# Will this change to a Trainium2 kernel pass its check?

The kernel runs 3 model parts in a row (vith, minicpm2, bitnet) on the 8 cores of one Trainium2 chip. It is written with Tile and Bass and kept as a source tree under src/, which a build step joins into one file. The check builds it, runs it in the instruction-level simulator with the race detector on, and compares the outputs with a reference. The source before the change passes.

## The change

~~~diff
--- a/src/common/down.py
+++ b/src/common/down.py
@@ -1,8 +1,15 @@
-from src.common.dims import CORES, P
+from src.common.dims import BF16, CORES, P
 from src.common.matmul import accumulate, accumulate_last, fold
 PAIR = 2
-def partial(k, cfg, hid, w, w_tile, part):
-    nc, tokens = k.nc, hid.shape[2]
+def plan(arena, cfg, g, first, last):
+    arena.buf(f"{cfg.name}_hid{g.name}", (cfg.FF_P, cfg.FF_TILES - 1, g.tokens), BF16, first, last)
+    arena.buf(f"{cfg.name}_last{g.name}", (cfg.FF_P, g.tokens), BF16, first, last)
+def hidden(k, cfg, g, f):
+    last = f == cfg.FF_TILES - 1
+    return k.buf(f"{cfg.name}_last{g.name}")[:] if last else k.buf(f"{cfg.name}_hid{g.name}")[:, f, :]
+def partial(k, cfg, g, w, w_tile, part):
+    nc, tokens, hid = k.nc, g.tokens, [hidden(k, cfg, g, f) for f in range(cfg.FF_TILES)]
+    tiles = (*(k.buf(f"{cfg.name}_{n}{g.name}") for n in ("hid", "last")), w_tile, part)
     for a in range(0, cfg.TILES, PAIR):
         bank, acc = k.banks.whole("mm", (P, PAIR, tokens))
         out = part[:, :, a : a + PAIR, :].rearrange("p s m t -> p m s t")
@@ -11,13 +18,13 @@
             groups = []
             for m in range(PAIR):
                 cols = slice((a + m) * P, (a + m + 1) * P)
-                groups.append((acc[:, m, :], [(w[: cfg.FF_P, f, cols], hid[: cfg.FF_P, f, :]) for f in range(cfg.FF_TILES)]))
+                groups.append((acc[:, m, :], [(w[: cfg.FF_P, f, cols], hid[f]) for f in range(cfg.FF_TILES)]))
             if not a:
                 return accumulate_last(nc, groups)
             return [accumulate(nc, *g) for g in groups][-1]
         def move(on_dve):
             return nc.vector.tensor_copy(out, moved) if on_dve else nc.scalar.copy(out, moved)
-        k.pipeline.step("down", (bank, hid, w_tile, part), fill, move)
+        k.pipeline.step("down", (bank, *tiles), fill, move)
         yield
 def folded(k, recv):
     tiles, mine = recv.shape[2], recv.shape[3]
--- a/src/common/order.py
+++ b/src/common/order.py
@@ -1,8 +1,4 @@
-from concourse import mybir
-SYNC = mybir.DependencyInfo(mybir.DependencyClass.Sync, mybir.DependencyReason.DATA)
 def gpsimd_behind(k, value):
     touched = k.scratch((1, 1), value.dtype, "touched", 1)
     k.nc.gpsimd.tensor_copy(touched[:], value[:1, :1])
-def sync_behind(k, inst):
-    k.tc.add_manual_dep(k.nc.sync.nop().ins, inst.ins.name, SYNC, reason="loads behind it")
 
--- a/src/common/stream.py
+++ b/src/common/stream.py
@@ -1,7 +1,5 @@
 from dataclasses import dataclass
-from itertools import groupby
 from src.common.dims import P, size
-from src.common.order import sync_behind
 RING = 8
 FULL = (RING, 512 * 1024)
 WINDOW = (6, 160 * 1024)
@@ -17,43 +15,46 @@
         self.k, self.n, self.at = k, 0, 0
         self.depth, self.piece = FULL
         self.sems = [k.tc.alloc_semaphore(f"stream{i}") for i in range(RING)]
-        self.todo, self.begun = [], []
-    def later(self, *loads):
+        self.gate, self.open = k.tc.alloc_semaphore("gate"), 0
+        self.todo, self.sizes, self.left = [], None, 0
+    def later(self, kbs, *loads):
         self.depth, self.piece = WINDOW
-        self.todo += loads
-    def window(self, kb, behind=None):
-        sync_behind(self.k, behind or self.k.nc.tensor.nop())
-        taken, left = [], kb * 1024
-        while left > 0 and (self.begun or self.todo):
-            if not self.begun:
-                self.todo.pop(0)()
-            piece = self.begun.pop(0)
-            taken.append(piece)
-            left -= total(piece[1][0])
-        for _, group in groupby(taken, key=lambda piece: piece[0].name):
-            group = list(group)
-            self._section(group[0][0], [piece for _, piece in group])
-    def windows(self, *kbs):
-        for kb in kbs:
-            self.window(kb)
+        self.todo, self.sizes, self.next = list(loads), [kb * 1024 for kb in kbs], 0
+        self.left = self.sizes[0]
+    def window(self, n=1):
+        for _ in range(n):
+            with self.k.tc.tile_critical(name=f"window{self.open}", done={}):
+                self.k.nc.tensor.nop().then_inc(self.gate, 1)
+            self.open += 1
+        while self.todo and self.next < self.open:
+            self.todo.pop(0)()
+    def windows(self, times):
+        for _ in range(times):
+            self.window()
             yield
     def fill(self, tile, copies):
-        pieces = [p for dst, src in copies for p in split(dst, src, self.piece)]
-        if self.todo or self.begun or (self.depth, self.piece) == WINDOW:
-            self.begun += [(tile, p) for p in pieces]
-        else:
-            self._section(tile, pieces)
-    def _section(self, tile, pieces):
-        sync, self.n = self.k.nc.sync, self.n + 1
+        pieces = [(self._window_of(d), d, s) for dst, src in copies for d, s in split(dst, src, self.piece)]
+        sync, self.n, opened = self.k.nc.sync, self.n + 1, 0
         sems = [self.sems[(self.at + i) % self.depth] for i in range(min(self.depth, len(pieces)))]
         self.at += len(pieces)
         done = {(s, 16 * len(range(j, len(pieces), self.depth))): [tile[:]] for j, s in enumerate(sems)}
         with self.k.tc.tile_critical(name=f"load{self.n}", done=done):
-            for i, (dst, src) in enumerate(pieces):
+            for i, (window, dst, src) in enumerate(pieces):
                 sem, turn = sems[i % self.depth], i // self.depth
                 if turn:
                     sync.wait_ge(sem, 16 * turn)
+                if window > opened:
+                    sync.wait_ge(self.gate, window)
+                    opened = window
                 sync.dma_start(out=dst, in_=src).then_inc(sem, 16)
+    def _window_of(self, dst):
+        if self.sizes is None:
+            return 0
+        while self.left <= 0 and self.next + 1 < len(self.sizes):
+            self.next += 1
+            self.left += self.sizes[self.next]
+        self.left -= total(dst)
+        return self.next + 1
     def issue(self, loads):
         for buf in dict.fromkeys(load.buf for load in loads):
             tile, copies = self.k.buf(buf), []
--- a/src/minicpm2/ffn.py
+++ b/src/minicpm2/ffn.py
@@ -5,7 +5,7 @@
 from src.common.matmul import accumulate
 from src.minicpm2.config import C as c
 def up(k, g):
-    nc, h, hid, w = k.nc, box(k, f"{g.name}0", CORES, c.TILES, g.mine), k.buf(f"m_hid{g.name}"), k.buf("m_wgu")
+    nc, h, w = k.nc, box(k, f"{g.name}0", CORES, c.TILES, g.mine), k.buf("m_wgu")
     both = k.scratch((P, g.tokens), F32, "norm_both", 2)
     for f in range(c.FF_TILES):
         cols = slice(f * c.FF_P, (f + 1) * c.FF_P)
@@ -22,11 +22,11 @@
         nc.vector.scalar_tensor_tensor(s, t, 1.0, s, ALU.add, ALU.mult)
         yield
         accumulate(nc, rise, [(w[:, 1, m, cols], by_owner(h, m)) for m in range(c.TILES)])
-        nc.vector.tensor_mul(hid[:, f, :], s, rise)
+        nc.vector.tensor_mul(down.hidden(k, c, g, f), s, rise)
         yield
 def run(k, g):
     yield from up(k, g)
-    yield from down.partial(k, c, k.buf(f"m_hid{g.name}"), k.buf("m_wdown"), k.buf("m_wdown"), k.buf("m_part"))
+    yield from down.partial(k, c, g, k.buf("m_wdown"), k.buf("m_wdown"), k.buf("m_part"))
 def send(k, g):
     scatter_tiles(k, arrived(k, g), k.buf("m_part")[:])
 def arrived(k, g):
--- a/src/minicpm2/plan.py
+++ b/src/minicpm2/plan.py
@@ -1,3 +1,4 @@
+from src.common import down
 from src.common.dims import BF16, CHUNKS, CORES, F32, P
 from src.common.groups import GROUPS
 from src.common.stream import Load
@@ -37,7 +38,7 @@
         a.buf(f"m_mixT{g.name}", (P, c.TILES, n), BF16, out, out)
         a.buf(f"m_x1{g.name}", (P, c.TILES, n), F32, out, leave)
         a.buf(f"m_h2{g.name}", (P, c.TILES, n), BF16, out, ffn)
-        a.buf(f"m_hid{g.name}", (c.FF_P, c.FF_TILES, g.tokens), BF16, *{"A": ("m_ffnA", "m_ffnA"), "B": ("m_ffnB2", "b_out")}[g.name])
+        down.plan(a, c, g, *{"A": ("m_ffnA", "m_ffnA"), "B": ("m_ffnB2", "b_out")}[g.name])
         a.buf(f"m_y{g.name}", (P, c.TILES, n), BF16, leave, "b_ffn")
         a.buf(f"m_rows{g.name}", (n, c.D + (1024 if g is GROUPS[0] else 0)), BF16, leave, "b_ffn")
 def load_out(k, stream, half):
--- a/src/schedule.py
+++ b/src/schedule.py
@@ -75,18 +75,24 @@
     run(weave(v_qkv.run(k, A), *spread(v_norm_in.turn(k, B, 0), 3, count=3)))
     small = chain(*(call(v_norm_in.turn_own_rows, k, g) for g in (A, B)), m_rope.make(k), call(b_rope.make, k))
     run(weave(v_qkv.run(k, B), *spread(small, 2)))
+WINDOWS = [
+    900, *[430] * 7,
+    *[350] * 3, *[300] * 4,
+    *[350] * 4, *[350] * 5, *[400] * 7,
+    500, 400, 400, 400, 700, 700, *[400] * 4, *[400] * 6, 0,
+]
 def load_later(k, stream):
     issue = lambda loads: lambda: stream.issue(loads)
     out = lambda half: lambda: m_plan.load_out(k, stream, half)
-    stream.later(out(0), out(1), lambda: m_plan.load_hidden(k, stream), issue(m_plan.DOWN_LOADS), issue(b_plan.LOADS[:3]))
-    stream.later(lambda: b_cache.load_values(k, stream), issue(b_plan.LOADS[3:4]), issue(b_plan.LOADS[4:5]))
-    stream.later(issue(b_plan.LOADS[5:]), lambda: b_plan.load_down(k, stream))
+    hidden, values, down = (lambda f=f: f(k, stream) for f in (m_plan.load_hidden, b_cache.load_values, b_plan.load_down))
+    first, b = (out(0), out(1), hidden, issue(m_plan.DOWN_LOADS)), b_plan.LOADS
+    stream.later(WINDOWS, *first, issue(b[:3]), values, issue(b[3:4]), issue(b[4:5]), issue(b[5:]), down)
 def vith_middle(k, stream):
     b_cache.load_keys(k, stream)
     stream.issue(m_plan.LOADS)
     load_later(k, stream)
     run(v_attention.run(k))
-    stream.window(800, k.wire.sent)
+    stream.window()
     run(v_out_proj.project(k, A))
     run(weave(v_out_proj.normalize(k, A), *spread(v_out_proj.project(k, B), 1)))
     k.keys = b_cache.turn_keys(k)
@@ -95,25 +101,25 @@
     keep_warm(k, 2)
 def vith_to_minicpm2(k, stream):
     scale = m_qkv.scale_weights(k)
-    run(weave(v_ffn.run(k, A), *spread(stream.windows(*[400] * 7), 2), *spread(scale, 1, times=6, count=2)))
+    run(weave(v_ffn.run(k, A), *spread(stream.windows(7), 2), *spread(scale, 1, times=6, count=2)))
     first = chain(call(v_handover.finish, k, A), m_norm_in.run(k, A))
     run(weave(v_ffn.run(k, B), (5, first, 2), (6, first, 1), (7, first, 0)))
     run(k.keys)
-    run(weave(m_qkv.heads(k, A), *spread(stream.windows(300, 300, 300), 3)))
+    run(weave(m_qkv.heads(k, A), *spread(stream.windows(3), 3)))
     v_handover.finish(k, B)
     second = m_norm_in.run(k, B)
     run(limit(second, 1))
-    loads = stream.windows(250, 250, 250, 250)
+    loads = stream.windows(4)
     run(weave(m_attention.run(k, A), (1, second, 1), (2, second, 0), *spread(loads, 4)))
 def minicpm2(k, stream):
     project, norms = m_out_proj.project(k, A), m_out_proj.normalize(k, A)
-    project = weave(project, *spread(stream.windows(350, 350, 350, 350), 1))
+    project = weave(project, *spread(stream.windows(4), 1))
     run(weave(m_qkv.heads(k, B), (2, chain(project, limit(norms, 1)), 0), (3, norms, 1), (4, norms, 0)))
     ffn = m_ffn.run(k, A)
-    run(weave(m_attention.run(k, B), *spread(ffn, 3), *spread(stream.windows(*[350] * 5), 4)))
-    run(weave(ffn, *spread(stream.windows(*[400] * 7), 1)))
+    run(weave(m_attention.run(k, B), *spread(ffn, 3), *spread(stream.windows(5), 4)))
+    run(weave(ffn, *spread(stream.windows(7), 1)))
     m_ffn.send(k, A)
-    run(weave(m_out_proj.project(k, B), *spread(b_qkv.scale_weights(k), 1, times=4, count=5)))
+    run(m_out_proj.project(k, B))
     rows = chain(*(v_handover.turn_rows(k, g) for g in (A, B)))
     run(weave(m_out_proj.normalize(k, B), *spread(rows, 1, times=2, count=2)))
     run(b_norm_in.run(k))
@@ -122,26 +128,26 @@
     run(m_handover.turn_rows(k, A))
     b_norm_in.send_rows(k)
     v_handover.send_rows(k)
-    run(limit(ffn, 1), stream.windows(500))
+    run(b_qkv.scale_weights(k), limit(ffn, 1), stream.windows(1))
     b_norm_in.in_order(k)
     b_qkv.run(k)
     b_qkv.send(k)
-    run(weave(limit(ffn, 3), *spread(stream.windows(400, 400, 400), 1)))
+    run(weave(limit(ffn, 3), *spread(stream.windows(3), 1)))
     b_attention.turn_heads(k)
     gpsimd_behind(k, k.buf("b_cols")[:, 0, :])
     m_handover.send_rows(k, A)
-    run(weave(b_attention.attend(k), *spread(stream.windows(700, 700), 1)))
+    run(weave(b_attention.attend(k), *spread(stream.windows(2), 1)))
     b_attention.send(k)
     v_handover.store(k)
     m_handover.store(k, A)
-    run(weave(limit(ffn, 4), *spread(stream.windows(*[400] * 4), 1)))
+    run(weave(limit(ffn, 4), *spread(stream.windows(4), 1)))
     b_out_proj.project(k)
     b_out_proj.send(k)
-    run(weave(ffn, *spread(stream.windows(*[400] * 6), 1)))
+    run(weave(ffn, *spread(stream.windows(6), 1)))
     m_ffn.send(k, B)
 def bitnet(k, stream):
     b_out_proj.turn(k)
-    run(stream.windows(10**5))
+    run(stream.windows(1))
     b_out_proj.inverse_rms(k)
     b_ffn.up(k)
     b_ffn.send(k)
--- a/src/vith/ffn.py
+++ b/src/vith/ffn.py
@@ -14,7 +14,7 @@
         accumulate(nc, acc[:, f : f + 1], [(w[:, i, f * P : (f + 1) * P], b[:, i : i + 1]) for i in range(c.TILES)])
     nc.vector.tensor_add(k.buf("v_bup")[:], acc, vectors.cols(k, "vith_b_up"))
 def up(k, g):
-    nc, h, hid = k.nc, box(k, f"{g.name}0", CORES, c.TILES, g.mine), k.buf(f"v_hid{g.name}")
+    nc, h = k.nc, box(k, f"{g.name}0", CORES, c.TILES, g.mine)
     w_up = plan.w_up(k)
     for f in range(c.FF_TILES):
         acc = k.bank("mm", (P, g.tokens))
@@ -24,11 +24,11 @@
             r = norms.rows_of(k, g)
         scaled = k.scratch((P, g.tokens), F32, "p", 3)
         nc.vector.tensor_mul(scaled[:], acc, r)
-        nc.scalar.activation(hid[:, f, :], scaled[:], ACT.Gelu_apprx_tanh, bias=k.buf("v_bup")[:, f : f + 1])
+        nc.scalar.activation(down.hidden(k, c, g, f), scaled[:], ACT.Gelu_apprx_tanh, bias=k.buf("v_bup")[:, f : f + 1])
         yield
 def run(k, g):
     part = k.buf("v_part")
     yield from up(k, g)
-    yield from down.partial(k, c, k.buf(f"v_hid{g.name}"), plan.w_down(k), k.buf("v_hidden"), part)
+    yield from down.partial(k, c, g, plan.w_down(k), k.buf("v_hidden"), part)
     scatter_tiles(k, box(k, f"{g.name}1", CORES, c.TILES, g.mine), part[:])
 
--- a/src/vith/plan.py
+++ b/src/vith/plan.py
@@ -1,3 +1,4 @@
+from src.common import down
 from src.common.dims import BF16, CHUNKS, CORES, F32, P
 from src.common.groups import GROUPS
 from src.common.stream import Load
@@ -48,7 +49,7 @@
         a.buf(f"v_mixT{g.name}", (P, c.TILES, n), BF16, "v_out", "v_out")
         a.buf(f"v_x1{g.name}", (P, c.TILES, n), F32, "v_out", after)
         a.buf(f"v_h2{g.name}", (P, c.TILES, n), BF16, "v_out", ffn)
-        a.buf(f"v_hid{g.name}", (P, c.FF_TILES, g.tokens), BF16, ffn, ffn)
+        down.plan(a, c, g, ffn, ffn)
         a.buf(f"v_rows{g.name}", (n, c.D), BF16, "m_ffnA2", "m_ffnB2")
 def w_up(k):
     return k.buf("v_hidden")[:, 0, :].rearrange("p (k n) -> p k n", k=c.TILES)
~~~

## Review

The diff replaces SYNC dependencies for weight loads with a gate semaphore counted by window, and moves scale_weights of b_qkv in src/schedule.py. Which steps stand before and after each stream window?

~~~text
$ cat -n src/schedule.py | sed -n '60,139p'
60	    v_plan.load_hidden(k, stream)
61	    consts.make(k)
62	    v_norm_in.load_own_rows(k, pid)
63	    stats = [v_norm_in.statistics(k, t) for t in A.range]
64	    for t, (low, r) in zip(A.range, stats):
65	        v_norm_in.apply(k, t, low, r)
66	    stats = [v_norm_in.statistics(k, t) for t in B.range[:1]]
67	    keep_warm(k, 12)
68	    v_norm_in.prepare(k)
69	    run(v_norm_in.turn(k, A, 1))
70	    stats += [v_norm_in.statistics(k, t) for t in B.range[1:]]
71	    for t, (low, r) in zip(B.range, stats):
72	        v_norm_in.apply(k, t, low, r)
73	    vectors.turn(k)
74	    v_qkv.prepare(k)
75	    run(weave(v_qkv.run(k, A), *spread(v_norm_in.turn(k, B, 0), 3, count=3)))
76	    small = chain(*(call(v_norm_in.turn_own_rows, k, g) for g in (A, B)), m_rope.make(k), call(b_rope.make, k))
77	    run(weave(v_qkv.run(k, B), *spread(small, 2)))
78	def load_later(k, stream):
79	    issue = lambda loads: lambda: stream.issue(loads)
80	    out = lambda half: lambda: m_plan.load_out(k, stream, half)
81	    stream.later(out(0), out(1), lambda: m_plan.load_hidden(k, stream), issue(m_plan.DOWN_LOADS), issue(b_plan.LOADS[:3]))
82	    stream.later(lambda: b_cache.load_values(k, stream), issue(b_plan.LOADS[3:4]), issue(b_plan.LOADS[4:5]))
83	    stream.later(issue(b_plan.LOADS[5:]), lambda: b_plan.load_down(k, stream))
84	def vith_middle(k, stream):
85	    b_cache.load_keys(k, stream)
86	    stream.issue(m_plan.LOADS)
87	    load_later(k, stream)
88	    run(v_attention.run(k))
89	    stream.window(800, k.wire.sent)
90	    run(v_out_proj.project(k, A))
91	    run(weave(v_out_proj.normalize(k, A), *spread(v_out_proj.project(k, B), 1)))
92	    k.keys = b_cache.turn_keys(k)
93	    fill = chain(call(v_ffn.fold_bias, k), limit(k.keys, 5))
94	    run(weave(v_out_proj.normalize(k, B), *spread(fill, 1, times=3, count=2)))
95	    keep_warm(k, 2)
96	def vith_to_minicpm2(k, stream):
97	    scale = m_qkv.scale_weights(k)
98	    run(weave(v_ffn.run(k, A), *spread(stream.windows(*[400] * 7), 2), *spread(scale, 1, times=6, count=2)))
99	    first = chain(call(v_handover.finish, k, A), m_norm_in.run(k, A))
100	    run(weave(v_ffn.run(k, B), (5, first, 2), (6, first, 1), (7, first, 0)))
101	    run(k.keys)
102	    run(weave(m_qkv.heads(k, A), *spread(stream.windows(300, 300, 300), 3)))
103	    v_handover.finish(k, B)
104	    second = m_norm_in.run(k, B)
105	    run(limit(second, 1))
106	    loads = stream.windows(250, 250, 250, 250)
107	    run(weave(m_attention.run(k, A), (1, second, 1), (2, second, 0), *spread(loads, 4)))
108	def minicpm2(k, stream):
109	    project, norms = m_out_proj.project(k, A), m_out_proj.normalize(k, A)
110	    project = weave(project, *spread(stream.windows(350, 350, 350, 350), 1))
111	    run(weave(m_qkv.heads(k, B), (2, chain(project, limit(norms, 1)), 0), (3, norms, 1), (4, norms, 0)))
112	    ffn = m_ffn.run(k, A)
113	    run(weave(m_attention.run(k, B), *spread(ffn, 3), *spread(stream.windows(*[350] * 5), 4)))
114	    run(weave(ffn, *spread(stream.windows(*[400] * 7), 1)))
115	    m_ffn.send(k, A)
116	    run(weave(m_out_proj.project(k, B), *spread(b_qkv.scale_weights(k), 1, times=4, count=5)))
117	    rows = chain(*(v_handover.turn_rows(k, g) for g in (A, B)))
118	    run(weave(m_out_proj.normalize(k, B), *spread(rows, 1, times=2, count=2)))
119	    run(b_norm_in.run(k))
120	def minicpm2_to_bitnet(k, stream):
121	    ffn = m_ffn.run(k, B)
122	    run(m_handover.turn_rows(k, A))
123	    b_norm_in.send_rows(k)
124	    v_handover.send_rows(k)
125	    run(limit(ffn, 1), stream.windows(500))
126	    b_norm_in.in_order(k)
127	    b_qkv.run(k)
128	    b_qkv.send(k)
129	    run(weave(limit(ffn, 3), *spread(stream.windows(400, 400, 400), 1)))
130	    b_attention.turn_heads(k)
131	    gpsimd_behind(k, k.buf("b_cols")[:, 0, :])
132	    m_handover.send_rows(k, A)
133	    run(weave(b_attention.attend(k), *spread(stream.windows(700, 700), 1)))
134	    b_attention.send(k)
135	    v_handover.store(k)
136	    m_handover.store(k, A)
137	    run(weave(limit(ffn, 4), *spread(stream.windows(*[400] * 4), 1)))
138	    b_out_proj.project(k)
139	    b_out_proj.send(k)
~~~

The printed lines list the call sites: 48 windows, from 1+7+3+4+4+5+7+1+3+2+4+6 in lines 89-139 and the diff, plus 1 in bitnet, equal to the 48 entries of WINDOWS; what separates loads from old readers was not shown. The diff edits src/common/stream.py: how do issue and split treat tiles and pieces?

~~~text
$ cat -n src/common/stream.py | sed -n '1,80p'
1	from dataclasses import dataclass
2	from itertools import groupby
3	from src.common.dims import P, size
4	from src.common.order import sync_behind
5	RING = 8
6	FULL = (RING, 512 * 1024)
7	WINDOW = (6, 160 * 1024)
8	@dataclass
9	class Load:
10	    buf: str
11	    src: str
12	    layout: str = "(k p) n -> p k n"
13	    p: int = P
14	    cols: tuple = ()
15	class Stream:
16	    def __init__(self, k):
17	        self.k, self.n, self.at = k, 0, 0
18	        self.depth, self.piece = FULL
19	        self.sems = [k.tc.alloc_semaphore(f"stream{i}") for i in range(RING)]
20	        self.todo, self.begun = [], []
21	    def later(self, *loads):
22	        self.depth, self.piece = WINDOW
23	        self.todo += loads
24	    def window(self, kb, behind=None):
25	        sync_behind(self.k, behind or self.k.nc.tensor.nop())
26	        taken, left = [], kb * 1024
27	        while left > 0 and (self.begun or self.todo):
28	            if not self.begun:
29	                self.todo.pop(0)()
30	            piece = self.begun.pop(0)
31	            taken.append(piece)
32	            left -= total(piece[1][0])
33	        for _, group in groupby(taken, key=lambda piece: piece[0].name):
34	            group = list(group)
35	            self._section(group[0][0], [piece for _, piece in group])
36	    def windows(self, *kbs):
37	        for kb in kbs:
38	            self.window(kb)
39	            yield
40	    def fill(self, tile, copies):
41	        pieces = [p for dst, src in copies for p in split(dst, src, self.piece)]
42	        if self.todo or self.begun or (self.depth, self.piece) == WINDOW:
43	            self.begun += [(tile, p) for p in pieces]
44	        else:
45	            self._section(tile, pieces)
46	    def _section(self, tile, pieces):
47	        sync, self.n = self.k.nc.sync, self.n + 1
48	        sems = [self.sems[(self.at + i) % self.depth] for i in range(min(self.depth, len(pieces)))]
49	        self.at += len(pieces)
50	        done = {(s, 16 * len(range(j, len(pieces), self.depth))): [tile[:]] for j, s in enumerate(sems)}
51	        with self.k.tc.tile_critical(name=f"load{self.n}", done=done):
52	            for i, (dst, src) in enumerate(pieces):
53	                sem, turn = sems[i % self.depth], i // self.depth
54	                if turn:
55	                    sync.wait_ge(sem, 16 * turn)
56	                sync.dma_start(out=dst, in_=src).then_inc(sem, 16)
57	    def issue(self, loads):
58	        for buf in dict.fromkeys(load.buf for load in loads):
59	            tile, copies = self.k.buf(buf), []
60	            for load in (x for x in loads if x.buf == buf):
61	                src = self.k.ins[load.src].rearrange(load.layout, p=load.p)
62	                a, b = load.cols or (0, src.shape[2])
63	                copies.append((tile[: load.p, :, a:b], src))
64	            self.fill(tile, copies)
65	def total(v):
66	    n = size(v.dtype)
67	    for d in v.shape:
68	        n *= d
69	    return n
70	def split(dst, src, most):
71	    k, n = dst.shape[1], -(-total(dst) // most)
72	    step = max(1, k // n)
73	    whole = [(dst[:, i : min(i + step, k)], src[:, i : min(i + step, k)]) for i in range(0, k, step)]
74	    parts = -(-n // k)
75	    if parts == 1 or len(dst.shape) != 3:
76	        return whole
77	    wide = -(-dst.shape[2] // parts)
78	    return [(d[:, :, a : a + wide], s[:, :, a : a + wide]) for d, s in whole for a in range(0, dst.shape[2], wide)]
79	def burst(k, name, tile, copies, engine):
80	    sem = k.tc.alloc_semaphore(name)
~~~

The diff calls arena.buf, k.buf, tile_critical and the sync queue, and a gated load holds the sync queue until later windows. Which lines of src/ define phases and buffer release, and which use nc.sync or a critical section?

~~~text
$ grep -rnE 'sync\.|tile_critical|def buf|def phase|\.phase\(|\.enter\(|release|def weave|def spread|def limit|def load_|wait_ge|def step|PHASES|class ' src
src/main.py:13:    arena = Arena(schedule.PHASES)
src/main.py:14:    consts.plan(arena, schedule.PHASES[0], schedule.PHASES[-1])
src/main.py:15:    vectors.plan(arena, schedule.PHASES[0], schedule.PHASES[-1])
src/main.py:17:    exchange.plan(arena, schedule.PHASES[0], schedule.PHASES[-1])
src/minicpm2/plan.py:16:PHASES = {"A": ("v_ffnB", "m_qkvA", "m_qkvB", "m_ffnA", "m_ffnB"), "B": ("m_qkvA", "m_qkvB", "m_ffnA2", "b_attn", "b_out")}
src/minicpm2/plan.py:33:        n, (arrive, attn, out, ffn, leave) = g.mine, PHASES[g.name]
src/minicpm2/plan.py:43:def load_out(k, stream, half):
src/minicpm2/plan.py:47:def load_hidden(k, stream):
src/schedule.py:34:PHASES = [
src/schedule.py:78:def load_later(k, stream):
src/common/layer.py:3:class Layer:
src/common/arena.py:8:class Buffer:
src/common/arena.py:36:class Arena:
src/common/arena.py:40:    def buf(self, name, shape, dtype, first, last, over=""):
src/common/groups.py:4:class Group:
src/common/banks.py:11:class Banks:
src/common/stream.py:9:class Load:
src/common/stream.py:15:class Stream:
src/common/stream.py:51:        with self.k.tc.tile_critical(name=f"load{self.n}", done=done):
src/common/stream.py:55:                    sync.wait_ge(sem, 16 * turn)
src/common/stream.py:56:                sync.dma_start(out=dst, in_=src).then_inc(sem, 16)
src/common/stream.py:81:    with k.tc.tile_critical(name=name, done={(sem, 16 * len(copies)): [tile[:]]}):
src/common/order.py:7:    k.tc.add_manual_dep(k.nc.sync.nop().ins, inst.ins.name, SYNC, reason="loads behind it")
src/common/weave.py:11:def limit(steps, n):
src/common/weave.py:16:def weave(main, *script):
src/common/weave.py:28:def spread(steps, first, every=1, times=100, count=1):
src/common/exchange.py:18:class Move:
src/common/exchange.py:26:class Wire:
src/common/softmax.py:4:class Item:
src/common/softmax.py:46:class Rows:
src/common/pipeline.py:2:class Pipeline:
src/common/pipeline.py:7:    def step(self, name, tiles, fill, move):
src/common/pipeline.py:11:        with self.k.tc.tile_critical(name=f"{name}{self.n}", done={(made, 1): [], (moved, 1): [t[:] for t in tiles]}):
src/common/pipeline.py:13:            (nc.vector if on_dve else nc.scalar).wait_ge(made, 1)
src/common/kernel.py:2:class Kernel:
src/common/kernel.py:8:    def buf(self, name):
src/vith/norm_in.py:12:        nc.sync.dma_start(out=x[:, t, :], in_=k.ins["vith_x"][t * P : (t + 1) * P, :])
src/vith/norm_in.py:13:def load_gains(k):
src/vith/norm_in.py:16:def load_bias(k):
src/vith/norm_in.py:18:def load_own_rows(k, pid):
(51 lines in all)
~~~

The list and stream.py showed one critical per group of a tile's pieces, cut per window once later() has run, with waits on its own ring semaphores, and pipeline.py line 11 sections that name their tiles; the phase rules were not shown beyond src/common/arena.py lines 36-40. The diff passes done={} with the gate: where does the library define tile_critical and its treatment of semaphores?

~~~text
$ grep -rnE 'tile_critical|alloc_semaphore|critical.*(clear|done)|done.*(critical|clear)' lib/concourse
(library or docs, not printed)
~~~

The search pointed to lib/concourse/tile_rust.pyi, where line 734 declares alloc_semaphore and line 849 tile_critical. What does the library say of section entry, of semaphores with a done table, and of an empty done table, which the gate in the diff uses?

~~~text
$ cat -n lib/concourse/tile_rust.pyi | sed -n '849,928p'
(library or docs, not printed)
~~~

Lines 849-855 of tile_rust.pyi gave the signature only; section entry, clears and an empty done table were not answered there. Which lines of docs/ say how a critical section with a done table enters, waits and treats its semaphores?

~~~text
$ grep -rnE 'done=|done table|critical.*(semaphore|clear|engine|zero)|semaphore.*critical' docs
(library or docs, not printed)
~~~

The search pointed to lines 118-160 and 324 of docs/trainium-docs/programming-models/02-tile.md; the last warns of a wait scheduled before its increment. For the gate, whose increment and waits sit in different sections, what is the rule on entry waits, on value counting and on an empty done table?

~~~text
$ cat -n docs/trainium-docs/programming-models/02-tile.md | sed -n '116,172p'
(library or docs, not printed)
~~~

Lines 153 and 157 answer part of it: Tile adds the count at entry to a body's waits on a listed semaphore, so the unlisted gate likely keeps absolute counts, and each body instruction is held behind what was scheduled before it on its own tensors. An empty done table is not named there. Hazards: a reader before a tile's last gate (deadlock), other sync-queue work behind a gated load, memory reuse, hid's two tiles. What sizes and phases do the hunk's m_plan tiles have?

~~~text
$ cat -n src/minicpm2/plan.py | sed -n '1,64p'
1	from src.common.dims import BF16, CHUNKS, CORES, F32, P
2	from src.common.groups import GROUPS
3	from src.common.stream import Load
4	from src.minicpm2.config import C as c
5	from src.minicpm2.config import K, Q, TURNED
6	ALL = ("core_a", "core_b", "hbm")
7	SHARDS = {f"minicpm2_{n}": (None, ALL) for n in ("w_q", "w_k", "w_v", "w_gate", "w_up")}
8	SHARDS["minicpm2_w_down"] = (ALL, None)
9	VECTORS = [("minicpm2_g_a", c.TILES, P), ("minicpm2_g_m", c.TILES, P)]
10	LOADS = [
11	    Load("m_wqkv", "minicpm2_w_q", cols=(0, Q)),
12	    Load("m_wqkv", "minicpm2_w_k", cols=(Q, Q + K)),
13	    Load("m_wqkv", "minicpm2_w_v", cols=(Q + K, Q + 2 * K)),
14	]
15	DOWN_LOADS = [Load("m_wdown", "minicpm2_w_down", p=c.FF_P)]
16	PHASES = {"A": ("v_ffnB", "m_qkvA", "m_qkvB", "m_ffnA", "m_ffnB"), "B": ("m_qkvA", "m_qkvB", "m_ffnA2", "b_attn", "b_out")}
17	def plan(a):
18	    a.buf("m_cs_rows", (P, 2, CHUNKS, TURNED), BF16, "start", "v_attn")
19	    a.buf("m_cs", (P, 2, 2, c.T), BF16, "start", "m_qkvB")
20	    a.buf("m_perm", (P, P), BF16, "start", "m_qkvB")
21	    a.buf("m_sign", (P, 3), F32, "start", "v_attn")
22	    a.buf("m_wqkv", (P, c.TILES, Q + 2 * K), BF16, "v_qkv", "m_qkvB")
23	    for half in range(2):
24	        a.buf(f"m_wo{half}", (P, c.TILES // 2, c.D), BF16, "v_out", "m_ffnA2")
25	    a.buf("m_wgu", (P, 2, c.TILES, c.FF_TILES * c.FF_P), BF16, "m_qkvA", "b_attn", over="v_hidden")
26	    a.buf("m_wdown", (c.FF_P, c.FF_TILES, c.D), BF16, "v_ffnA", "b_out")
27	    a.buf("m_qA", (P, c.T), BF16, "m_qkvA", "m_qkvB")
28	    a.buf("m_qB", (c.HD, c.T), BF16, "m_qkvA", "m_qkvB")
29	    a.buf("m_kk", (P, c.T), BF16, "m_qkvA", "m_qkvB")
30	    a.buf("m_v", (P, CHUNKS, c.HD), BF16, "m_qkvA", "m_qkvB")
31	    a.buf("m_part", (P, CORES, c.TILES, GROUPS[0].mine), BF16, "m_ffnA", "b_out")
32	    for g in GROUPS:
33	        n, (arrive, attn, out, ffn, leave) = g.mine, PHASES[g.name]
34	        a.buf(f"m_x{g.name}", (P, c.TILES, n), BF16, arrive, "m_ffnA2")
35	        a.buf(f"m_h{g.name}", (P, c.TILES, n), BF16, arrive, attn)
36	        a.buf(f"m_mix{g.name}", (P, g.chunks, c.COLS), BF16, attn, out)
37	        a.buf(f"m_mixT{g.name}", (P, c.TILES, n), BF16, out, out)
38	        a.buf(f"m_x1{g.name}", (P, c.TILES, n), F32, out, leave)
39	        a.buf(f"m_h2{g.name}", (P, c.TILES, n), BF16, out, ffn)
40	        a.buf(f"m_hid{g.name}", (c.FF_P, c.FF_TILES, g.tokens), BF16, *{"A": ("m_ffnA", "m_ffnA"), "B": ("m_ffnB2", "b_out")}[g.name])
41	        a.buf(f"m_y{g.name}", (P, c.TILES, n), BF16, leave, "b_ffn")
42	        a.buf(f"m_rows{g.name}", (n, c.D + (1024 if g is GROUPS[0] else 0)), BF16, leave, "b_ffn")
43	def load_out(k, stream, half):
44	    tile, n = k.buf(f"m_wo{half}"), c.TILES // 2
45	    src = k.ins["minicpm2_w_o"].rearrange("(p k) n -> p k n", p=P)[:, half * n : (half + 1) * n, :]
46	    stream.fill(tile, [(tile[:], src)])
47	def load_hidden(k, stream):
48	    tile = k.buf("m_wgu")
49	    copies = [(tile[:, i], k.ins[n].rearrange("(k p) n -> p k n", p=P)) for i, n in enumerate(("minicpm2_w_gate", "minicpm2_w_up"))]
50	    stream.fill(tile, copies)
~~~

Lines 17-50 show m_wo0, m_wo1 from v_out, m_wgu over v_hidden from m_qkvA, and m_wdown, with sizes in symbols. The diff's window() may issue a load as its predecessor's last window opens. What values do the widths have, and which bitnet loads follow?

~~~text
$ grep -rnE '^ *(D|Q|K|T|HD|HEADS|FF|FF_P|FF_TILES|TILES|COLS|CORES|CHUNKS|C|P|LAYER|DIM)( *,.*)? = |Layer\(|Load\("b_|buf\(f?"(b_w|b_v|b_k|v_w|v_hidden)|FF_(P|TILES)\b.*(return|:) |return .*(//|ceil)' src
src/minicpm2/config.py:2:C = Layer("minicpm2", T=512, D=1536, HEADS=3, HD=64, FF_P=120, FF_TILES=4, EPS=1e-6, SCALE=0.125, Y_SCALE=0.194)
src/minicpm2/config.py:4:Q, K = C.COLS, C.HD
src/minicpm2/plan.py:40:        a.buf(f"m_hid{g.name}", (c.FF_P, c.FF_TILES, g.tokens), BF16, *{"A": ("m_ffnA", "m_ffnA"), "B": ("m_ffnB2", "b_out")}[g.name])
src/minicpm2/ffn.py:18:        t, s = pair[: c.FF_P, 0, :], pair[: c.FF_P, 1, :]
src/common/down.py:14:                groups.append((acc[:, m, :], [(w[: cfg.FF_P, f, cols], hid[: cfg.FF_P, f, :]) for f in range(cfg.FF_TILES)]))
src/common/layer.py:9:    FF_P: int
src/common/layer.py:10:    FF_TILES: int
src/common/layer.py:16:        return self.D // 128
src/common/arena.py:22:        return -(-n // GRAIN) * GRAIN
src/common/dims.py:2:P = 128
src/common/dims.py:3:CORES = 8
src/common/dims.py:10:CHUNKS = 4
src/vith/config.py:2:C = Layer("vith", T=512, D=1280, HEADS=2, HD=80, FF_P=128, FF_TILES=5, EPS=1e-6, SCALE=0.111803399)
src/vith/plan.py:37:    a.buf("v_wo", (P, c.TILES, c.D), BF16, "start", "v_out")
src/vith/plan.py:38:    a.buf("v_hidden", (P, 2, c.FF_TILES * c.D), BF16, "start", "v_ffnB")
src/vith/plan.py:54:    return k.buf("v_hidden")[:, 0, :].rearrange("p (k n) -> p k n", k=c.TILES)
src/vith/plan.py:56:    return k.buf("v_hidden")[:, 1, :].rearrange("p (k n) -> p k n", k=c.FF_TILES)
src/vith/plan.py:59:    stream.fill(k.buf("v_hidden"), [(w, k.ins[n].rearrange("(k p) n -> p k n", p=P)) for w, n in pairs])
src/vith/ffn.py:32:    yield from down.partial(k, c, k.buf(f"v_hid{g.name}"), plan.w_down(k), k.buf("v_hidden"), part)
src/vith/out_proj.py:7:    yield from residual.project(k, c, mix, [k.buf("v_wo")], k.buf(f"v_mixT{g.name}"), k.buf(f"v_x{g.name}")[:], k.buf(f"v_x1{g.name}")[:])
src/vith/qkv.py:21:        pairs = [(hT[:, i, rows], k.buf("v_wv")[:, i, :]) for i in range(c.TILES)]
src/bitnet/config.py:3:C = Layer("bitnet", T=96, D=2560, HEADS=20, HD=128, FF_P=128, FF_TILES=4, EPS=1e-6, SCALE=0.088388348)
src/bitnet/plan.py:11:    Load("b_wqkv", "bitnet_w_q", cols=(0, Q_OWN)),
src/bitnet/plan.py:12:    Load("b_wqkv", "bitnet_w_k", cols=(Q_OWN, Q_OWN + KV_OWN)),
src/bitnet/plan.py:13:    Load("b_wqkv", "bitnet_w_v", cols=(Q_OWN + KV_OWN, Q_OWN + 2 * KV_OWN)),
src/bitnet/plan.py:14:    Load("b_wo", "bitnet_w_o"),
src/bitnet/plan.py:15:    Load("b_wg", "bitnet_w_gate", "(p k) n -> p k n"),
src/bitnet/plan.py:16:    Load("b_wu", "bitnet_w_up", "(p k) n -> p k n"),
src/bitnet/plan.py:19:    a.buf("b_kn", (P, PAIRS // 4, 4, c.HD), BF16, "v_qkv", "v_ffnB")
src/bitnet/plan.py:20:    a.buf("b_kT", (P, PAIRS, PAST), BF16, "v_out", "b_attn")
src/bitnet/plan.py:21:    a.buf("b_vn", (PAST, PAIRS, c.HD), BF16, "m_qkvB", "b_attn")
src/bitnet/plan.py:22:    a.buf("b_wqkv", (P, c.TILES, Q_OWN + 2 * KV_OWN), BF16, "m_qkvA", "b_qkv")
src/bitnet/plan.py:23:    a.buf("b_wo", (P, c.TILES, Q_OWN), BF16, "m_ffnB", "b_out")
src/bitnet/plan.py:24:    a.buf("b_wg", (P, c.TILES, FF_OWN), BF16, "m_ffnB", "b_ffn")
src/bitnet/plan.py:25:    a.buf("b_wu", (P, c.TILES, FF_OWN), BF16, "b_out", "b_ffn", over="v_hidden")
src/bitnet/plan.py:26:    a.buf("b_wd", (c.FF_P, CORES, c.FF_TILES, Q_OWN), BF16, "b_attn", "end")
src/bitnet/plan.py:47:    tile, full = k.buf("b_wd"), c.FF_P * (c.FF_TILES - 1)
src/bitnet/plan.py:49:    copies = [(tile[:, :, f, :], rows[:, f * c.FF_P : (f + 1) * c.FF_P, :].rearrange("r p n -> p r n")) for f in range(c.FF_TILES - 1)]
src/bitnet/attention.py:6:COLS = c.HEADS * SEQ
src/bitnet/attention.py:29:    nc, q, kT = k.nc, k.buf("b_turned")[:, : c.HEADS, :], k.buf("b_kT")
(48 lines in all)
~~~

The widths give m_wo 4608 KB (2 x 128 x 6 x 1536 x 2 B), m_wgu 2880, m_wdown 1440; m_wgu is due through window 19. The lines did not show m_wgu's phase check or b_vn's size. What are PAIRS, PAST and the OWN widths, the phase list, the weave rules and the remaining sync-queue users?

~~~text
$ grep -rnE '(PAIRS|PAST|SEQS?|Q_OWN|KV_OWN|FF_OWN|KV)( *,.*)? = |^ +"start"|^ {4}"[vbm]_|nc\.sync|(script|steps)\b.*|next\(|stream\.fill|lambda k, stream|\.advance|\.at\(|SyncE|engine.*sync' src
src/minicpm2/rope.py:7:    burst(k, "rope_rows", rows, [(rows[:, i, :, :], k.ins[n].rearrange("(t p) f -> p t f", p=P)) for i, n in enumerate(names)], k.nc.sync)
src/minicpm2/plan.py:46:    stream.fill(tile, [(tile[:], src)])
src/minicpm2/plan.py:50:    stream.fill(tile, copies)
src/schedule.py:35:    "start", "v_qkv", "v_attn", "v_out", "v_ffnA", "v_ffnB",
src/schedule.py:36:    "m_qkvA", "m_qkvB", "m_ffnA", "m_ffnA2", "m_ffnB", "m_ffnB2", "b_qkv", "b_attn", "b_out", "b_ffn", "end",
src/common/groups.py:23:    return next(g for g in GROUPS if t in g.range)
src/common/stream.py:47:        sync, self.n = self.k.nc.sync, self.n + 1
src/common/order.py:7:    k.tc.add_manual_dep(k.nc.sync.nop().ins, inst.ins.name, SYNC, reason="loads behind it")
src/common/weave.py:11:def limit(steps, n):
src/common/weave.py:13:        if next(steps, "end") == "end":
src/common/weave.py:16:def weave(main, *script):
src/common/weave.py:18:    for n, steps, count in script:
src/common/weave.py:19:        at.setdefault(n, []).append((steps, count))
src/common/weave.py:22:        for steps, count in at.pop(n, ()):
src/common/weave.py:23:            yield from limit(steps, count or 10**6)
src/common/weave.py:26:        for steps, count in at[n]:
src/common/weave.py:27:            yield from limit(steps, count or 10**6)
src/common/weave.py:28:def spread(steps, first, every=1, times=100, count=1):
src/common/weave.py:29:    return [(first + i * every, steps, count) for i in range(times)]
src/common/vectors.py:20:    burst(k, "vectors", rows, copies, k.nc.sync)
src/vith/norm_in.py:12:        nc.sync.dma_start(out=x[:, t, :], in_=k.ins["vith_x"][t * P : (t + 1) * P, :])
src/vith/norm_in.py:17:    burst(k, "bias_v", k.buf("v_bv"), [(k.buf("v_bv")[:], k.ins["vith_b_v"].unsqueeze(0))], k.nc.sync)
src/vith/plan.py:59:    stream.fill(k.buf("v_hidden"), [(w, k.ins[n].rearrange("(k p) n -> p k n", p=P)) for w, n in pairs])
src/bitnet/config.py:5:KV = 5
src/bitnet/config.py:7:SEQ = C.T // CORES
src/bitnet/config.py:8:PAST = 128
src/bitnet/config.py:9:PAIRS = SEQ * KV
src/bitnet/config.py:10:Q_OWN, KV_OWN = C.D // CORES, KV * C.HD // CORES
src/bitnet/config.py:11:FF_OWN = 3456 // CORES
src/bitnet/rope.py:10:    burst(k, "b_rope_rows", rows, copies, k.nc.sync)
src/bitnet/plan.py:51:    stream.fill(tile, copies)
src/bitnet/ffn.py:46:    k.nc.sync.dma_start(out=out[:, :], in_=every.rearrange("p r n -> p (r n)"))
src/bitnet/cache.py:8:    stream.fill(tile, [(tile[:], src)])
src/bitnet/cache.py:12:    stream.fill(tile, [(tile[i * PART : (i + 1) * PART, :, :], src[i]) for i in range(RUN)])
src/bitnet/out_proj.py:8:    k.nc.sync.dma_start(out=k.buf("b_gm")[:], in_=k.ins["bitnet_g_m"].partition_broadcast(c.T))
~~~

PAIRS is 60 and PAST 128, so b_vn is 1920 KB; weave.py lines 25-27 run leftover script; bitnet/out_proj.py line 8 and bitnet/ffn.py line 46 also use the sync queue, open hazard. The diff's down.plan splits hid in two; arena.py line 22 rounds sizes. How does the arena place, round and check live buffers?

~~~text
$ cat -n src/common/arena.py | sed -n '1,80p'
1	import random
2	from dataclasses import dataclass
3	from src.common.dims import P, size
4	LIMIT = 184 * 1024
5	GRAIN = 64
6	ORDERS = 600
7	@dataclass
8	class Buffer:
9	    name: str
10	    shape: tuple
11	    dtype: object
12	    first: int
13	    last: int
14	    over: str = ""
15	    offset: int = -1
16	    held: int = -1
17	    @property
18	    def bytes(self):
19	        n = size(self.dtype)
20	        for d in self.shape[1:]:
21	            n *= d
22	        return -(-n // GRAIN) * GRAIN
23	    def meets(self, other):
24	        return self.first <= max(other.last, other.held) and other.first <= max(self.last, self.held)
25	def fit(order):
26	    done, offsets = [], {}
27	    for b in order:
28	        at = 0
29	        for o in sorted((o for o in done if o.meets(b)), key=lambda o: offsets[o.name]):
30	            if offsets[o.name] - at >= b.bytes:
31	                break
32	            at = max(at, offsets[o.name] + o.bytes)
33	        offsets[b.name] = at
34	        done.append(b)
35	    return offsets
36	class Arena:
37	    def __init__(self, stages):
38	        self.at = {s: i for i, s in enumerate(stages)}
39	        self.buffers, self.tiles, self.pool = {}, {}, None
40	    def buf(self, name, shape, dtype, first, last, over=""):
41	        assert name not in self.buffers and shape[0] <= P, name
42	        b = self.buffers[name] = Buffer(name, tuple(shape), dtype, self.at[first], self.at[last], over)
43	        if over:
44	            base = self.buffers[over]
45	            assert max(base.last, base.held) < b.first and b.bytes <= base.bytes, name
46	            base.held = b.last
47	    def solve(self):
48	        rng, best = random.Random(1), None
49	        for n in range(ORDERS):
50	            noise = {b.name: 1 + (0.6 * rng.random() if n else 0) for b in self.buffers.values()}
51	            order = sorted((b for b in self.buffers.values() if not b.over), key=lambda b: (-b.bytes * noise[b.name], b.first, b.name))
52	            offsets = fit(order)
53	            peak = max(offsets[b.name] + b.bytes for b in order)
54	            if best is None or peak < best[0]:
55	                best = (peak, offsets)
56	            if peak <= LIMIT:
57	                break
58	        self.peak = best[0]
59	        assert self.peak <= LIMIT, f"SBUF plan needs {self.peak} bytes"
60	        for b in self.buffers.values():
61	            b.offset = best[1][b.over or b.name]
62	    def open(self, pool):
63	        self.pool = pool
64	    def tile(self, name):
65	        if name not in self.tiles:
66	            b = self.buffers[name]
67	            self.tiles[name] = self.pool.tile(list(b.shape), b.dtype, name=name, tag=name, offset=b.offset)
68	        return self.tiles[name]
~~~

Lines 5-68 of arena.py show GRAIN 64, so splitting hid adds at most rounding bytes to its size, with an assertion on the peak; solve() sets the offsets and tiles are made at first use. bitnet/out_proj.py line 8, from the sync-queue list, loads b_gm. Is b_gm needed before the gate on window 42?

~~~text
$ cat -n src/bitnet/out_proj.py | sed -n '1,60p'
1	from src.bitnet.config import C as c
2	from src.bitnet.config import Q_OWN, SEQ
3	from src.common import norms
4	from src.common.dims import ACT, BF16, CORES, F32, P
5	from src.common.exchange import box, gather, sums
6	from src.common.matmul import accumulate
7	def load_gain(k):
8	    k.nc.sync.dma_start(out=k.buf("b_gm")[:], in_=k.ins["bitnet_g_m"].partition_broadcast(c.T))
9	def project(k):
10	    nc, mixT, x1 = k.nc, k.buf("b_mixT"), k.buf("b_x1")
11	    src = box(k, "A0", CORES, c.HEADS, SEQ).rearrange("p r h b -> p h r b")
12	    out = mixT[:].rearrange("p h (r b) -> p h r b", b=SEQ)
13	    half = c.HEADS // 2
14	    nc.vector.tensor_copy(out[:, :half], src[:, :half])
15	    nc.scalar.copy(out[:, half:], src[:, half:])
16	    acc = k.bank("mm", (c.T, Q_OWN))
17	    accumulate(nc, acc, [(mixT[:, h, :], k.buf("b_wo")[:, h, :]) for h in range(c.HEADS)])
18	    nc.vector.tensor_add(x1[:], acc, box(k, "X", Q_OWN)[: c.T])
19	    nc.vector.tensor_mul(k.buf("b_x1h")[:], x1[:], k.buf("b_gm")[:])
20	    sq = k.scratch((c.T, Q_OWN), F32, "row32", 3)
21	    nc.scalar.activation(sq[:], x1[:], ACT.Square, accum_out=k.buf("b_ssq")[:])
22	def send(k):
23	    begun = k.wire.begin(gather(box(k, "B1", CORES, Q_OWN)[: c.T], k.buf("b_x1h")[:], "R p n -> S p R n"))
24	    k.wire.finish(begun, sums(k, norms.turn(k, k.buf("b_ssq")[:])))
25	def turn(k):
26	    nc, rows, cols, step = k.nc, box(k, "B1", c.D)[: c.T, :], k.buf("b_h2T"), c.TILES // 4
27	    for n, a in enumerate(range(0, c.TILES, step)):
28	        ps = k.bank("sc", (P, step, c.T), BF16)
29	        for i in range(step):
30	            nc.tensor.transpose(ps[:, i, :], rows[:, a + i :: c.TILES], k.buf("ident")[: c.T, : c.T])
31	        k.copy(cols[:, a : a + step, :], ps)
32	def inverse_rms(k):
33	    nc = k.nc
34	    total = k.bank("st", (c.T, 1))
35	    nc.tensor.matmul(total, lhsT=k.buf("box_sums")[:], rhs=k.buf("ones32")[:CORES, :1], start=True, stop=True)
36	    r = norms.inverse_root(k, total, c.D, c.EPS)
37	    nc.vector.tensor_scalar_mul(k.buf("b_rms_diag")[:], k.buf("ident32")[: c.T, : c.T], r)
38	def spread_rms(k):
39	    out = k.bank("st", (P, c.T))
40	    k.nc.tensor.matmul(out, lhsT=k.buf("ones32")[: c.T, :], rhs=k.buf("b_rms_diag")[:], start=True, stop=True)
41	    k.nc.scalar.copy(k.buf("b_rms")[:], out)
~~~

The last lines show project reading b_gm on DVE at line 19, before window 42; load_gain's call was not shown, so its place in the sync queue stays open, though schedule.py lines 60-139 hold no call to it.

## Verdict

1. The change replaces sections cut per window by one section per load, whose DMAs wait on absolute gate counts raised by PE nops. Docs lines 153 and 157: Tile adds the entry count to waits on listed semaphores, and holds each body instruction behind what was scheduled before it on its own tensors; the unlisted gate likely stays absolute.
2. Reader before its gate (weighs most). The calls open 48 windows, as WINDOWS has entries; weave.py lines 25-27 drain leftovers. Cumulative KB: 4610 at window 10, 7560 at 19, 8960 at 23, 11710 at 30, 13410 at 34, 15210 at 37, 17210 at 42, 19210 at 47. m_wo ends at 4608 (window 10), m_wgu at 7488 (19), m_wdown at 8928 (23), b_wqkv at 11328 (29 or 30), b_vn at 13248 (34), b_wo at 14848 (37). m_out_proj, m_ffn, the moved scale_weights, attend and b_out_proj.project come later. Down starts at ffn step 9, after window 24. No cycle.
3. Early reuse: m_wgu is issued at window 10, after v_ffnB; b_wu at 42, after the 1+3+4 up steps of group B. Closed.
4. Split hid: both tiles are listed in the pipeline step; arena rounding is 64 bytes. The peak was not computed: open, likely fits.
5. Sync queue: b_gm's load behind b_wg, gated to 42, would be a hazard. load_gain's caller was not read: open, likely early.
6. An empty done table is likely distinct from None, so without entry wait: open. The kernel likely passes.

Forecast: passes.

## The check

~~~text
tile_stack_vith_minicpm2_bitnet.py: 49 modules, 1737 lines
Relative error of output 0 in the simulator: 3.502e-03
Relative error of output 1 in the simulator: 3.950e-03
Relative error of output 2 in the simulator: 6.561e-03
1 passed
~~~

## What the pass rests on

The check passed with errors of 3.502e-03, 3.950e-03 and 6.561e-03, so the forecast held. Line 113 of src/schedule.py before the change starts ffn at step 3 and the windows at step 4. With m_wgu's tail assigned past window 19, does the kernel still get through the first up step?

The budgets in WINDOWS keep the last gate of m_wgu ahead of its first reader on PE. m_wgu ends at 7488 KB and the budgets reach 7560 KB at window 19, before m_ffn.up of group A. With windows 16 to 19 at zero, 7560 KB is reached at window 23. The first up step then waits on PE for the whole tile, while the sync queue waits for gate counts that PE raises only behind that step. The run should deadlock.

~~~diff
--- a/src/schedule.py
+++ b/src/schedule.py
@@ -78,7 +78,7 @@
 WINDOWS = [
     900, *[430] * 7,
     *[350] * 3, *[300] * 4,
-    *[350] * 4, *[350] * 5, *[400] * 7,
+    *[0] * 4, *[350] * 5, *[400] * 7,
     500, 400, 400, 400, 700, 700, *[400] * 4, *[400] * 6, 0,
 ]
 def load_later(k, stream):
~~~

Deadlock, likely in the run on all 8 cores: sync waits for the gate semaphore at 20, while PE waits for the stream semaphores of m_wgu in the first up step.

~~~text
tile_stack_vith_minicpm2_bitnet.py: 49 modules, 1737 lines
E   concourse.bass_interp.DeadlockException: Deadlock detected!
Core 1 deadlocked waiting for Sem109 (gate), sem=19 is_ge 20 in I-1863
Core 1 deadlocked waiting for Sem148 (DVE_88), sem=183 is_ge 203 in I-2567
Core 1 deadlocked waiting for Sem102 (stream1), sem=192 is_ge 224 in I-12088
Core 1 deadlocked waiting for Sem164 (Activation_88), sem=72 is_ge 73 in I-2386
Core 1 deadlocked waiting for Sem163 (PE_88), sem=1085 is_ge 1101 in I-2385
(cores stuck: [0, 1, 2, 3, 4, 5, 6, 7]; every core's waits and its program are in check.log)
1 failed
~~~

## Why

In the changed src/common/stream.py, one section loads the whole of m_wgu, and its DMAs on the sync queue wait for counts of the semaphore gate, raised by PE nops. WINDOWS in src/schedule.py puts m_wgu's last piece in window 19, opened before m_ffn.up of group A. That version passed. With budgets 16 to 19 at zero, that piece falls in window 23; all 8 cores were stuck, core 1 with gate at 19 waiting for 20. That edit also shifted later tiles, and the runs do not isolate their gates, the split hid or the moved scale_weights. In these versions, the kernel passed where m_wgu's load waited for PE points ahead of its first reader, and deadlocked where its last piece waited for a point behind it.

Read before the verdict: src/schedule.py:60-139, src/common/stream.py:1-80, lib/concourse/tile_rust.pyi:849-928, docs/trainium-docs/programming-models/02-tile.md:116-172, src/minicpm2/plan.py:1-64, src/common/arena.py:1-80, src/bitnet/out_proj.py:1-60.
